# Will this change to a Trainium2 kernel pass its check?

The kernel runs 3 model parts in a row (ditl, mixerb, mamba370) on the 8 cores of one Trainium2 chip. It is written with Tile and Bass and kept as a source tree under src/, which a build step joins into one file. The check builds it, runs it in the instruction-level simulator with the race detector on, and compares the outputs with a reference. The source before the change passes.

## The change

~~~diff
--- a/src/common/exchange.py
+++ b/src/common/exchange.py
@@ -1,6 +1,6 @@
 BUFFER = {
     "mod_a": "mod_all_a", "mod_b": "mod_all_b",
-    "mix_b": "mix_all_b", "mix_a": "mix_all_a",
+    "att_b_0": "part_all_b_0", "att_b_1": "part_all_b_1", "att_a_0": "part_all_a_0", "att_a_1": "part_all_a_1",
     "h2_b": "h2_all_b", "root_b": "root_all_b", "h2_a": "h2_all_a", "root_a": "root_all_a",
     "part_b_0": "part_all_b_0", "part_b_1": "part_all_b_1", "part_a_0": "part_all_a_0", "part_a_1": "part_all_a_1",
     "y0_b": "y0_all_b", "y0_rest": "y0_rest_b", "y0_a": "y0_all_a",
@@ -28,9 +28,9 @@
     def scatter(self, name, mine):
         dims = " ".join("abcd"[: len(mine.shape) - 2])
         self._send(name, mine, rearrange=f"R p S {dims} -> S p R {dims}")
-    def scatter_parts(self, name):
+    def scatter_parts(self, name, mine=None):
         for half in ("_0", "_1"):
-            self.scatter(name + half, self.prog.sb(name + half))
+            self.scatter(name + half, self.prog.sb((mine or name) + half))
     def let_pass(self, buffer):
         nc = self.prog.nc
         nc.gpsimd.keepalive_nop([nc.gpsimd.lower_ap(self.prog.sb(buffer)[:])])
--- a/src/common/memory_map.py
+++ b/src/common/memory_map.py
@@ -59,7 +59,8 @@
 _put("w_q", [128, 8, 128], BF16, "boot", "qkv")
 _put("w_k", [128, 8, 128], BF16, "boot", "qkv")
 _put("w_v", [128, 8, 128], BF16, "boot", "qkv")
-_put("w_o", [128, 8, 1024], BF16, "boot", "proj")
+_put("w_o", [128, 1024], BF16, "boot", "attn")
+_at["next"] += 14_336
 _put("w_up", [128, 8, 512], BF16, "boot", "ffn")
 for _n in "01":
     _put("w_dn_" + _n, [128, 2, 1024], BF16, "boot", "sum0")
@@ -99,7 +100,7 @@
 for _h in "ba":
     _put("hid_" + _h, [128, 4, 256], BF16, "ffn", "sum0", at=_x - 8192 if _h == "b" else None)
     for _n in "01":
-        _put(f"part_{_h}_{_n}", [128, 8, 4, 32], BF16, "ffn", "sum1")
+        _put(f"part_{_h}_{_n}", [128, 8, 4, 32], BF16, "attn", "sum1")
 _put("rows_t", [1, 4, 768], BF16, "proj", "sum0", at=WORK)
 _put("w_up2", [128, 8, 512], BF16, "proj", "ffn", at=BUFFERS["hT"][0])
 _put("pre", [128, 4, 256], F32, "ffn", "ffn", at=BUFFERS["w_q"][0])
@@ -148,7 +149,6 @@
 _put("mod_all_a", [128, 8, 16], F32, "boot", "end", at=164_864)
 _put("mod_all_b", [128, 8, 32], F32, "boot", "end")
 for _h in "ba":
-    _put("mix_all_" + _h, [128, 8, 32], BF16, "boot", "end")
     _put("h2_all_" + _h, [128, 8, 8, 32], BF16, "boot", "sum1")
     for _n in "01":
         _put(f"part_all_{_h}_{_n}", [128, 8, 4, 32], BF16, "boot", "sum1")
--- a/src/common/mlp.py
+++ b/src/common/mlp.py
@@ -20,7 +20,7 @@
         made.append(act.up(nc.scalar.activation(hid[:, m, :], pre[:, m, :], ACTF.Gelu_apprx_tanh, bias=bias[:, m : m + 1])))
     return made
 def down_parts(prog, sec, w, hid, parts, made, groups, free=(), midway=None):
-    nc, pe, act, dve = prog.nc, prog.pe, prog.act, prog.dve
+    nc, pe, act, dve, copied = prog.nc, prog.pe, prog.act, prog.dve, {}
     last = hid.shape[1] - 1
     for m in range(last + 1):
         pe.after(made[m] if made else None)
@@ -41,10 +41,12 @@
             lane.after(ready)
             m_copy = lane.up(nc.vector.tensor_copy(dst, src) if lane is dve else nc.scalar.copy(dst, src))
             sec.free(m_copy, part)
+            copied[bank] = m_copy
             sec.hold(lane, prog.banks.pair(bank // 2))
             if midway and i == len(groups) // 2 - 1:
                 midway()
     sec.hold(pe, hid)
+    return copied
 def rows_of(w):
     return [w[:, m, :] for m in range(w.shape[1])]
 def add_up(prog, sec, out, parts, begun=False):
--- a/src/ditl/attention.py
+++ b/src/ditl/attention.py
@@ -1,5 +1,5 @@
 from concourse import mybir
-from src.common import idle
+from src.common.mlp import down_parts
 from src.ditl import mod, own, qkv
 from src.ditl.config import HALF, ROW_AT
 ALU, ACTF, BF16 = mybir.AluOpType, mybir.ActivationFunctionType, mybir.dt.bfloat16
@@ -7,6 +7,7 @@
 UNITS = [(qt, head) for half in (1, 0) for head in (0, 1) for qt in (2 * half, 2 * half + 1)]
 S_BANKS, ST_BANKS, O_BANKS = (0, 1, 2), (3, 4, 5), (6, 7)
 TURN_AT = 512
+PARTS = ((4, (0, 1)), (3, (2, 3)), (0, (4, 5)), (5, (6, 7)))
 def attend(prog):
     sb, pe, act, dve = prog.sb, prog.pe, prog.act, prog.dve
     with prog.section("attention") as sec:
@@ -29,9 +30,9 @@
         a.scale("b")
         a.exped[2] = mod.rest(prog, sec, a.exped[2])
         a.turn("b")
+        a.project("b")
         a.scores(5, 6, 7)
         a.rows(2)
-        idle.keep_warm(prog, sec, ST_BANKS[0], 1)
         a.exponentials(2)
         a.rows(3, dve)
         a.exponentials(3)
@@ -40,8 +41,9 @@
         a.values(3)
         a.scale("a")
         a.turn("a")
+        a.project("a")
         queries = [a.queries(g) for g in range(4)]
-        sec.hold(pe, *queries, *prog.both("kz"), sb("val"), sb("ident"), sb("neg_max"), *prog.both("probT"), sb("mixed"))
+        sec.hold(pe, *queries, *prog.both("kz"), sb("val"), sb("ident"), sb("neg_max"), *prog.both("probT"), sb("mixed"), sb("w_o"))
         sec.hold(act, *queries, *prog.both("probT"), *prog.banks.pairs)
         sec.hold(dve, sb("stat2"), sb("neg_max"), sb("val"), sb("mixed"), sb("qz_a1"), *prog.banks.pairs)
 class Attention:
@@ -109,5 +111,10 @@
             inst = nc.tensor.transpose(out[:, i, :], sb("mixed")[:, i, :], sb("ident")[:])
         dve.after(pe.up(inst))
         self.sent = dve.up(nc.vector.tensor_copy(dest[:].rearrange("p (b r) t -> p b (r t)", b=2), out))
-        self.sec.free(self.sent, dest)
+    def project(self, half):
+        sb, sec = self.prog.sb, self.sec
+        mix = sb("mixT_" + half)[:].rearrange("p r t -> p (r t)").unsqueeze(1)
+        copied = down_parts(self.prog, sec, [sb("w_o")[:]], mix, self.prog.both("part_" + half), [self.sent], PARTS, free=(None, None, None, self.exped[2]))
+        self.max[3] = copied[0]
+        self.exped[1], self.exped[2], self.exped[3] = (copied[b] for b in (4, 5, 3))
 
--- a/src/ditl/loads.py
+++ b/src/ditl/loads.py
@@ -21,8 +21,8 @@
     mod, w = sb("w_mod_b"), ins["ditl_w_mod"]
     parts = [(mod[:, i : i + 1024], w[:, 2048 + i : 3072 + i]) for i in range(0, 4096, 1024)]
     down = ins["ditl_w_down"]
-    mats = [matrix(sb(n), ins["ditl_" + n][:, :], run=1024) for n in ("w_o", "w_up")]
-    return [(mod, parts)] + mats + [matrix(sb(f"w_dn_{i}"), down[256 * i : 256 * i + 256, :]) for i in range(2)]
+    out = [(mod, parts), (sb("w_o"), [(sb("w_o")[:], ins["ditl_w_o"][:, :])]), matrix(sb("w_up"), ins["ditl_w_up"][:, :], run=1024)]
+    return out + [matrix(sb(f"w_dn_{i}"), down[256 * i : 256 * i + 256, :], run=1024) for i in range(2)]
 def sliced(prog):
     sb, ins, pid = prog.sb, prog.ins, prog.rank["pool"]
     own = [(sb("xo")[32 * i : 32 * i + 32, :], ins["ditl_x"][bass.ds(pid * 32 + 256 * i, 32), :]) for i in range(2)]
@@ -31,5 +31,5 @@
     cores = ("core_a", "core_b", "hbm")
     out = {"ditl_" + n: (None, cores) for n in ("cond", "w_q", "w_k", "w_v", "w_up")}
     out |= {"ditl_" + n: (cores,) for n in ("b_q", "b_k", "b_v", "b_up")}
-    return out | {"ditl_w_mod": (cores, None), "ditl_w_down": (cores, None)}
+    return out | {"ditl_" + n: (cores, None) for n in ("w_mod", "w_o", "w_down")}
 
--- a/src/ditl/plan.py
+++ b/src/ditl/plan.py
@@ -12,7 +12,7 @@
     attention.attend(prog)
     prog.exchange.gather("mod_b", prog.sb("mod_mine_b"))
     for half in "ba":
-        prog.exchange.scatter("mix_" + half, prog.sb("mixT_" + half))
+        prog.exchange.scatter_parts("att_" + half, "part_" + half)
     mod.add_rest(prog)
     own.biases(prog)
 def project(prog):
--- a/src/ditl/proj.py
+++ b/src/ditl/proj.py
@@ -1,6 +1,7 @@
 from concourse import mybir
 from src.common import idle
 from src.common.elementwise import along
+from src.common.mlp import add_up
 from src.common.own_norm import center, deviation, squares
 from src.ditl import fold
 from src.ditl.config import EPS, FT, GATE1, OWN
@@ -15,7 +16,7 @@
         idle.keep_warm(prog, sec, WARM_BANK, 2)
         squares(prog, sec, sb("h2_b")[:], center(prog, sec, sb("h2_b"), sb("x1h_b"), SUM_BANK, rounded))
         complete(prog, sec, "b")
-        sec.hold(pe, sb("w_o"), sb("mix_all_b"), sb("b_o_row"), sb("ones_row"))
+        sec.hold(pe, sb("b_o_row"), sb("ones_row"))
         sec.hold(dve, sb("mod"), sb("xoT"))
 def second(prog):
     sb, pe, dve = prog.sb, prog.pe, prog.dve
@@ -31,24 +32,14 @@
         idle.keep_warm(prog, sec, WARM_BANK, 2)
         deviation(prog, sec, sb("root_a"), range(FT), EPS, SQUARE_BANK, squared, rooted)
         idle.keep_warm(prog, sec, WARM_BANK, 7)
-        sec.hold(pe, sb("w_o"), sb("mix_all_a"), sb("b_o_row"), sb("ones_row"))
+        sec.hold(pe, sb("b_o_row"), sb("ones_row"))
         sec.hold(dve, sb("mod"), sb("xoT"))
 def attend_out(prog, sec, half):
-    nc, pe, w, mix = prog.nc, prog.pe, prog.sb("w_o"), prog.sb("mix_all_" + half)
-    bias, ones = prog.sb("b_o_row"), prog.sb("ones_row")[0:1, 0:OWN]
+    nc, bias, ones = prog.nc, prog.sb("b_o_row"), prog.sb("ones_row")[0:1, 0:OWN]
+    outs = [prog.banks.f32(b)[:, 0 : 4 * OWN] for b in BANKS[half]]
     for i in range(FT):
-        out = prog.banks.f32(BANKS[half][i // 4])[:, i % 4 * OWN : (i % 4 + 1) * OWN]
-        nc.tensor.matmul(out, bias[:, i * 128 : (i + 1) * 128], ones, start=i % 4 == 0, stop=False, skip_group_check=True)
-    done = []
-    for b in range(2):
-        out = prog.banks.f32(BANKS[half][b])
-        for ft in range(4):
-            for s in range(FT):
-                f = (4 * b + ft) * 128
-                inst = nc.tensor.matmul(out[:, ft * OWN : (ft + 1) * OWN], w[:, s, f : f + 128], mix[:, s, :],
-                                        start=False, stop=s == FT - 1, skip_group_check=True)
-        done.append(pe.up(inst))
-    return done
+        nc.tensor.matmul(outs[i // 4][:, i % 4 * OWN : (i % 4 + 1) * OWN], bias[:, i * 128 : (i + 1) * 128], ones, start=i % 4 == 0, stop=False, skip_group_check=True)
+    return [add_up(prog, sec, out, [part], begun=True) for out, part in zip(outs, prog.both("part_all_" + half))]
 def own_of(half):
     return slice(OWN, 2 * OWN) if half == "b" else slice(0, OWN)
 def residual(prog, sec, half, done):
~~~

## Review

The diff replaces the scatter of mixT and the w_o product in proj.py by partial sums sent through part_all buffers. This look asks how memory_map.py places w_o, the part tiles and their neighbours.

~~~text
$ cat -n src/common/memory_map.py | sed -n '1,80p'
1	from concourse import mybir
2	ORDER = (
3	    "boot", "mod", "norm1", "qkv", "attn", "proj", "ffn", "fin",
4	    "tok0", "chan0", "sum0", "tok1", "chan1", "sum1",
5	    "min", "mixing", "mout", "msum", "end",
6	)
7	PHASE = {name: i for i, name in enumerate(ORDER)}
8	F32, BF16 = mybir.dt.float32, mybir.dt.bfloat16
9	SLAB = 212_000
10	BUFFERS = {}
11	_at = {"next": 0}
12	def _put(name, shape, dtype, born, dies, at=None):
13	    size = 4 if dtype == F32 else 2
14	    for d in shape[1:]:
15	        size *= d
16	    off = _at["next"] if at is None else at
17	    BUFFERS[name] = (off, shape, dtype, PHASE[born], PHASE[dies])
18	    _at["next"] = off + size + -size % 32
19	    return _at["next"]
20	_put("ident", [128, 128], BF16, "boot", "end", at=0)
21	_put("zeros", [128, 512], BF16, "boot", "end")
22	_put("steps", [128, 256], BF16, "boot", "end")
23	_put("mask", [128, 128], BF16, "boot", "end")
24	_put("ones", [128, 128], BF16, "boot", "end")
25	_put("td_own", [128, 2, 3, 32], BF16, "boot", "sum1")
26	_put("b_td_own", [1, 2, 32], BF16, "boot", "sum1")
27	_put("b_v", [1, 128], BF16, "boot", "qkv")
28	_put("one", [1, 1], F32, "boot", "end")
29	_put("rms_mine", [128, 32], F32, "sum1", "min")
30	_put("rate", [128, 4], F32, "sum1", "mixing")
31	_put("ones_row", [1, 512], BF16, "boot", "end")
32	_put("vec_a", [14, 128], BF16, "boot", "attn")
33	_put("vec_m", [48, 128], BF16, "boot", "mod")
34	_put("vec_b", [74, 128], BF16, "boot", "attn")
35	_put("col_a", [128, 14], F32, "boot", "end")
36	_put("col_m", [128, 48], F32, "boot", "qkv")
37	_put("col_b", [128, 74], F32, "boot", "end")
38	_put("eps", [128, 2], F32, "boot", "end")
39	_put("power", [128, 2], F32, "boot", "end")
40	_put("heads", [128, 12], BF16, "boot", "end")
41	_put("cond_in", [1, 128], BF16, "boot", "mod")
42	_put("cond", [128, 1], BF16, "mod", "mod")
43	_put("mod_mine_a", [128, 16], F32, "mod", "mod")
44	_put("mod_mine_b", [128, 32], F32, "mod", "mod")
45	_put("mod", [128, 48], F32, "norm1", "end")
46	_put("stat1", [128, 4, 20], F32, "norm1", "norm1")
47	_put("gated", [128, 8], F32, "norm1", "end")
48	_put("shift2", [128, 8], BF16, "proj", "proj")
49	_put("b_up", [128, 4], F32, "proj", "ffn")
50	_put("cen", [128, 8, 32], F32, "proj", "end")
51	_put("sq", [128, 8, 32], BF16, "proj", "end")
52	_put("root_b", [128, 32], F32, "proj", "end")
53	_put("root_a", [128, 32], F32, "proj", "end")
54	_put("stat2", [128, 4], F32, "attn", "attn")
55	_put("neg_max", [128, 8], BF16, "attn", "attn")
56	_put("b_q8", [128, 1], F32, "qkv", "qkv")
57	_put("w_mod_a", [128, 2048], BF16, "boot", "mod", at=11_776)
58	_put("w_mod_b", [128, 4096], BF16, "boot", "mod")
59	_put("w_q", [128, 8, 128], BF16, "boot", "qkv")
60	_put("w_k", [128, 8, 128], BF16, "boot", "qkv")
61	_put("w_v", [128, 8, 128], BF16, "boot", "qkv")
62	_put("w_o", [128, 8, 1024], BF16, "boot", "proj")
63	_put("w_up", [128, 8, 512], BF16, "boot", "ffn")
64	for _n in "01":
65	    _put("w_dn_" + _n, [128, 2, 1024], BF16, "boot", "sum0")
66	for _i in range(2):
67	    _put(f"g_t{_i}", [128, 768], BF16, "boot", "sum1")
68	    _put(f"b_t{_i}", [128, 768], BF16, "boot", "sum1")
69	    _put(f"tu{_i}", [128, 2, 384], BF16, "boot", "sum1")
70	    _put(f"td{_i}", [128, 3, 256], BF16, "boot", "sum1")
71	    _put(f"cu{_i}", [128, 6, 384], BF16, "boot", "sum1")
72	    _put(f"cd{_i}", [128, 3, 768], BF16, "boot", "sum1")
73	_put("w_in", [128, 8, 772], BF16, "boot", "min")
74	_put("w_om", [128, 2, 1024], BF16, "boot", "mout")
75	for _i in range(4):
76	    _x = _put(f"x{_i}", [128, 1024], BF16, "boot", "norm1", at=110_208 if _i == 0 else None)
77	_put("xh", [128, 4, 1024], BF16, "norm1", "norm1")
78	_put("hT", [128, 8, 512], BF16, "norm1", "qkv")
79	WORK = BUFFERS["hT"][0] + 8192
80	for _n in ("b0", "b1", "a0", "a1"):
~~~

The diff moves part_b and part_a tiles to a life from attn to sum1. This look asks which addresses these and the receive buffers take in the second half of memory_map.py.

~~~text
$ cat -n src/common/memory_map.py | sed -n '81,160p'
81	    _put("qz_" + _n, [128, 256], BF16, "boot", "attn")
82	for _n in "01":
83	    _put("kz_" + _n, [128, 512], BF16, "boot", "attn")
84	_put("val", [128, 4, 2, 66], BF16, "boot", "attn")
85	for _i in range(2):
86	    _put(f"probT_{_i}", [128, 4, 256], BF16, "attn", "attn")
87	_put("mixed", [128, 2, 128], BF16, "attn", "attn")
88	_at["next"] = WORK + 11_776
89	_put("xo", [64, 1024], BF16, "boot", "norm1")
90	_put("xoT", [128, 8, 64], F32, "norm1", "proj")
91	for _h in "ba":
92	    _put("mixT_" + _h, [128, 8, 32], BF16, "attn", "proj")
93	    _put("x1_" + _h, [128, 8, 32], F32, "proj", "sum1")
94	    _put("x1h_" + _h, [128, 8, 32], BF16, "proj", "proj")
95	    _put("h2_" + _h, [128, 8, 32], BF16, "proj", "ffn")
96	    _put("y0_" + _h, [128, 8, 32], BF16, "fin", "min")
97	_put("diag", [128, 18, 128], BF16, "boot", "mixing")
98	_put("ub", [128, 4, 260], BF16, "boot", "min")
99	for _h in "ba":
100	    _put("hid_" + _h, [128, 4, 256], BF16, "ffn", "sum0", at=_x - 8192 if _h == "b" else None)
101	    for _n in "01":
102	        _put(f"part_{_h}_{_n}", [128, 8, 4, 32], BF16, "ffn", "sum1")
103	_put("rows_t", [1, 4, 768], BF16, "proj", "sum0", at=WORK)
104	_put("w_up2", [128, 8, 512], BF16, "proj", "ffn", at=BUFFERS["hT"][0])
105	_put("pre", [128, 4, 256], F32, "ffn", "ffn", at=BUFFERS["w_q"][0])
106	_put("y0_rows_b", [128, 2, 1024], BF16, "fin", "tok1", at=BUFFERS["hT"][0])
107	_put("y0_rows_a", [128, 2, 1024], BF16, "fin", "end")
108	_put("ht", [128, 2, 768], BF16, "tok0", "tok1", at=BUFFERS["w_mod_a"][0])
109	_put("u", [128, 3, 768], BF16, "tok0", "sum1")
110	_put("tu_root", [128, 2, 384], BF16, "tok0", "tok1")
111	_put("x1b", [128, 6, 2, 132], BF16, "chan0", "chan1")
112	_put("hidm", [128, 3, 256], BF16, "chan0", "chan1")
113	_put("pre_m", [128, 3, 256], F32, "chan0", "chan1")
114	_put("mean_diag", [128, 2, 128], BF16, "chan0", "chan1")
115	_put("junk", [128, 2, 128], BF16, "chan0", "chan1")
116	_put("wsum", [128, 384], BF16, "fin", "chan1")
117	_put("stat4", [128, 6], F32, "chan0", "chan1")
118	_put("root16", [128, 2], BF16, "chan0", "chan1")
119	_put("b_ch", [128, 3], F32, "fin", "chan1")
120	_put("b_c16", [128, 6], BF16, "fin", "chan1")
121	_at["next"] = WORK + 6144
122	for _i in range(2):
123	    for _n, _f in (("0", 4), ("1", 2)):
124	        _put(f"partm{_i}_{_n}", [128, 8, _f, 32], BF16, f"chan{_i}", f"sum{_i}")
125	_put("x2_own", [128, 6, 32], BF16, "sum0", "sum1")
126	_put("y1", [128, 6, 32], BF16, "sum1", "end")
127	_put("y1_rows", [128, 2, 768], BF16, "min", "end", at=WORK + 3072)
128	_put("stat3", [128, 2, 20], F32, "tok0", "chan1", at=BUFFERS["stat1"][0])
129	_put("uc", [128, 4, 256], BF16, "min", "mixing", at=BUFFERS["w_o"][0])
130	_put("gu", [128, 2, 256], F32, "min", "min")
131	_put("sg", [128, 2, 256], BF16, "min", "mixing")
132	for _n in ("dt_pre", "dt_low", "dt", "neg_run"):
133	    _put(_n, [128, 2, 4], F32, "min", "mixing")
134	_put("a", [128, 2, 4], BF16, "min", "mixing")
135	_put("fade", [128, 4, 384], BF16, "min", "mixing")
136	_put("lf", [128, 4, 384], BF16, "mixing", "mixing")
137	_put("vdt", [128, 2, 256], BF16, "mixing", "mixing")
138	for _n in ("m2", "sqm"):
139	    _put(_n, [128, 2, 256], BF16, "mixing", "mout")
140	for _n, _f in (("0", 5), ("1", 4)):
141	    _put(f"partu_{_n}", [128, 8, _f, 32], BF16, "mout", "msum")
142	_put("rst2", [128, 32], F32, "msum", "msum")
143	_put("tmp2", [128, 8, 32], F32, "msum", "msum")
144	for _n in "01":
145	    _put("y2_" + _n, [128, 4, 32], BF16, "msum", "end")
146	for _n in "01":
147	    _put("y2_row_" + _n, [32, 512], BF16, "msum", "end")
148	_put("mod_all_a", [128, 8, 16], F32, "boot", "end", at=164_864)
149	_put("mod_all_b", [128, 8, 32], F32, "boot", "end")
150	for _h in "ba":
151	    _put("mix_all_" + _h, [128, 8, 32], BF16, "boot", "end")
152	    _put("h2_all_" + _h, [128, 8, 8, 32], BF16, "boot", "sum1")
153	    for _n in "01":
154	        _put(f"part_all_{_h}_{_n}", [128, 8, 4, 32], BF16, "boot", "sum1")
155	_put("y0_all_a", [128, 8, 8, 32], BF16, "boot", "end")
156	_put("y0_all_b", [128, 8, 6, 32], BF16, "boot", "end")
157	_put("y0_rest_b", [128, 8, 2, 32], BF16, "boot", "end")
158	_put("rms_all", [128, 8, 32], F32, "boot", "end")
159	for _n, _f, _g in (("0", 4, 5), ("1", 2, 4)):
160	    _put("partm_all_" + _n, [128, 8, _f, 32], BF16, "boot", "end")
~~~

The diff adds four messages att_b_0 to att_a_1 that share receive buffers with the later part messages. This look asks how exchange.py sends, waits and orders reuse of one buffer.

~~~text
$ cat -n src/common/exchange.py | sed -n '1,80p'
1	BUFFER = {
2	    "mod_a": "mod_all_a", "mod_b": "mod_all_b",
3	    "mix_b": "mix_all_b", "mix_a": "mix_all_a",
4	    "h2_b": "h2_all_b", "root_b": "root_all_b", "h2_a": "h2_all_a", "root_a": "root_all_a",
5	    "part_b_0": "part_all_b_0", "part_b_1": "part_all_b_1", "part_a_0": "part_all_a_0", "part_a_1": "part_all_a_1",
6	    "y0_b": "y0_all_b", "y0_rest": "y0_rest_b", "y0_a": "y0_all_a",
7	    "partm0_0": "partm_all_0", "partm0_1": "partm_all_1", "x2": "x2_all",
8	    "partm1_0": "partm_all_0", "partm1_1": "partm_all_1", "y1": "y1_all",
9	    "rms": "rms_all", "partu_0": "partu_all_0", "partu_1": "partu_all_1",
10	    "y2_0": "y2_all_0", "y2_1": "y2_all_1",
11	}
12	class Exchange:
13	    def __init__(self, prog):
14	        self.prog = prog
15	        self.slot = {name: i for i, name in enumerate(BUFFER)}
16	    def open(self):
17	        outs = [self.prog.sb(name)[:] for name in dict.fromkeys(BUFFER.values())]
18	        return self.prog.tc.collective(replica_groups=[list(range(8))], sems=len(BUFFER), shared_outs=outs)
19	    def attach(self, handle):
20	        self.handle = handle
21	    def _send(self, name, mine, **pattern):
22	        sem, every = self.handle.sems[self.slot[name]], self.prog.sb(BUFFER[name])
23	        inc = self.handle.remote_dma_broadcast_einops(every[:], mine[:], remote_sem=sem, **pattern)
24	        self.handle.wait_inc(sem, inc, acquire=[every[:]])
25	    def gather(self, name, mine):
26	        dims = " ".join("abcd"[: len(mine.shape) - 1])
27	        self._send(name, mine, repeat=f"R p {dims} -> S p R {dims}")
28	    def scatter(self, name, mine):
29	        dims = " ".join("abcd"[: len(mine.shape) - 2])
30	        self._send(name, mine, rearrange=f"R p S {dims} -> S p R {dims}")
31	    def scatter_parts(self, name):
32	        for half in ("_0", "_1"):
33	            self.scatter(name + half, self.prog.sb(name + half))
34	    def let_pass(self, buffer):
35	        nc = self.prog.nc
36	        nc.gpsimd.keepalive_nop([nc.gpsimd.lower_ap(self.prog.sb(buffer)[:])])
37	    def settle(self, queue, loaded):
38	        engine = {"sp": self.prog.nc.sync}[queue]
39	        names = [name for name in dict.fromkeys(BUFFER.values()) if not name.startswith("y2")] + loaded
40	        engine.keepalive_nop([engine.lower_ap(self.prog.sb(name)[:]) for name in names])
~~~

The diff makes down_parts return its copies by bank. This look asks how down_parts picks banks, waits and engines, and how add_up sums the parts.

~~~text
$ cat -n src/common/mlp.py | sed -n '1,80p'
1	from concourse import mybir
2	ALU, ACTF = mybir.AluOpType, mybir.ActivationFunctionType
3	N = 256
4	def up_gelu(prog, sec, w, tiles, hid, bias, banks, scale):
5	    nc, pe, dve = prog.nc, prog.pe, prog.dve
6	    outs, done = [prog.banks.f32(banks[m])[:, 0:N] for m in range(hid.shape[1])], []
7	    for m, out in enumerate(outs):
8	        for k, tile in enumerate(tiles):
9	            inst = nc.tensor.matmul(out, w[:, k, m * 128 : (m + 1) * 128], tile, start=k == 0, stop=k == len(tiles) - 1)
10	        done.append(pe.up(inst))
11	    sec.hold(pe, w)
12	    sec.hold(dve, *(prog.banks.pair(pair) for pair in sorted({b // 2 for b in banks})))
13	    return gelu_scaled(prog, outs, done, scale[0], scale[1], hid, bias)
14	def gelu_scaled(prog, outs, done, factor, pre, hid, bias, first=0):
15	    nc, act, dve = prog.nc, prog.act, prog.dve
16	    made = []
17	    for m, out in enumerate(outs, first):
18	        dve.after(done[m - first])
19	        act.after(dve.up(nc.vector.tensor_tensor(pre[:, m, :], out, factor, ALU.mult)))
20	        made.append(act.up(nc.scalar.activation(hid[:, m, :], pre[:, m, :], ACTF.Gelu_apprx_tanh, bias=bias[:, m : m + 1])))
21	    return made
22	def down_parts(prog, sec, w, hid, parts, made, groups, free=(), midway=None):
23	    nc, pe, act, dve = prog.nc, prog.pe, prog.act, prog.dve
24	    last = hid.shape[1] - 1
25	    for m in range(last + 1):
26	        pe.after(made[m] if made else None)
27	        for i, (bank, tiles) in enumerate(groups):
28	            if m == 0 and i < len(free):
29	                pe.after(free[i])
30	            out = prog.banks.f32(bank)
31	            for k, ft in enumerate(tiles):
32	                inst = nc.tensor.matmul(out[:, k * N : (k + 1) * N], w[m][:, ft * 128 : (ft + 1) * 128], hid[:, m, :],
33	                                        start=m == 0 and k == 0, stop=m == last, skip_group_check=True)
34	            if m < last:
35	                continue
36	            ready = pe.up(inst)
37	            src = out[:, 0 : len(tiles) * N].rearrange("p (f r t) -> p f r t", f=len(tiles), r=8)
38	            part, first = parts[tiles[0] // 4], tiles[0] % 4
39	            dst = part[:, :, first : first + len(tiles), :].rearrange("p r f t -> p f r t")
40	            lane = (dve, act)[bank % 2]
41	            lane.after(ready)
42	            m_copy = lane.up(nc.vector.tensor_copy(dst, src) if lane is dve else nc.scalar.copy(dst, src))
43	            sec.free(m_copy, part)
44	            sec.hold(lane, prog.banks.pair(bank // 2))
45	            if midway and i == len(groups) // 2 - 1:
46	                midway()
47	    sec.hold(pe, hid)
48	def rows_of(w):
49	    return [w[:, m, :] for m in range(w.shape[1])]
50	def add_up(prog, sec, out, parts, begun=False):
51	    nc, pe, at = prog.nc, prog.pe, 0
52	    for part in parts:
53	        view = part[:].rearrange("p s f t -> p s (f t)")
54	        n = view.shape[2]
55	        for s in range(8):
56	            inst = nc.tensor.matmul(out[:, at : at + n], prog.sb("ident")[:], view[:, s], start=s == 0 and not begun, stop=s == 7, skip_group_check=begun)
57	        at += n
58	        m = pe.up(inst)
59	        sec.free(m, part)
60	    sec.free(m, prog.sb("ident"))
61	    return m
~~~

The diff inserts project("b") between turn("b") and scores(5, 6, 7). This look asks which banks the attention steps use and on which increments they wait.

~~~text
$ cat -n src/ditl/attention.py | sed -n '1,80p'
1	from concourse import mybir
2	from src.common import idle
3	from src.ditl import mod, own, qkv
4	from src.ditl.config import HALF, ROW_AT
5	ALU, ACTF, BF16 = mybir.AluOpType, mybir.ActivationFunctionType, mybir.dt.bfloat16
6	X = mybir.AxisListType.X
7	UNITS = [(qt, head) for half in (1, 0) for head in (0, 1) for qt in (2 * half, 2 * half + 1)]
8	S_BANKS, ST_BANKS, O_BANKS = (0, 1, 2), (3, 4, 5), (6, 7)
9	TURN_AT = 512
10	def attend(prog):
11	    sb, pe, act, dve = prog.sb, prog.pe, prog.act, prog.dve
12	    with prog.section("attention") as sec:
13	        a = Attention(prog, sec)
14	        a.scores(0, 1, 2)
15	        v = [qkv.values(prog, sec, 0)]
16	        a.scores(3)
17	        a.rows(0)
18	        v.append(qkv.values(prog, sec, 1))
19	        a.exponentials(0)
20	        a.rows(1)
21	        v.append(qkv.values(prog, sec, 2))
22	        qkv.copy_values(prog, 0, v[1])
23	        a.exponentials(1)
24	        v.append(qkv.values(prog, sec, 3))
25	        a.ready = qkv.copy_values(prog, 1, v[3])
26	        a.scores(4)
27	        a.values(0)
28	        a.values(1)
29	        a.scale("b")
30	        a.exped[2] = mod.rest(prog, sec, a.exped[2])
31	        a.turn("b")
32	        a.scores(5, 6, 7)
33	        a.rows(2)
34	        idle.keep_warm(prog, sec, ST_BANKS[0], 1)
35	        a.exponentials(2)
36	        a.rows(3, dve)
37	        a.exponentials(3)
38	        own.turn(prog, sec, a.filled[3])
39	        a.values(2)
40	        a.values(3)
41	        a.scale("a")
42	        a.turn("a")
43	        queries = [a.queries(g) for g in range(4)]
44	        sec.hold(pe, *queries, *prog.both("kz"), sb("val"), sb("ident"), sb("neg_max"), *prog.both("probT"), sb("mixed"))
45	        sec.hold(act, *queries, *prog.both("probT"), *prog.banks.pairs)
46	        sec.hold(dve, sb("stat2"), sb("neg_max"), sb("val"), sb("mixed"), sb("qz_a1"), *prog.banks.pairs)
47	class Attention:
48	    def __init__(self, prog, sec):
49	        self.prog, self.sec = prog, sec
50	        self.max, self.filled, self.exped, self.valued = {}, {}, {}, {}
51	        self.tiles = 0
52	    def queries(self, group):
53	        return self.prog.sb(f"qz_{'ba'[group // 2]}{group % 2}")
54	    def scores(self, *units):
55	        prog, nc, sb, pe, dve = self.prog, self.prog.nc, self.prog.sb, self.prog.pe, self.prog.dve
56	        for u in units:
57	            (qt, head), out = UNITS[u], prog.banks.f32(S_BANKS[u % 3])
58	            pe.after(self.max.get(u - 3), self.filled.get((u - 3) // 2))
59	            m = pe.up(nc.tensor.matmul(out, self.queries(u // 2)[:, qt % 2 * 128 : (qt % 2 + 1) * 128], sb(f"kz_{head}")[:], start=True, stop=True))
60	            dve.after(m)
61	            self.max[u] = dve.up(nc.vector.tensor_reduce(sb("neg_max")[:, u : u + 1], out, X, ALU.max, negate=True))
62	    def rows(self, group, lane=None):
63	        prog, nc, sb, pe, lane = self.prog, self.prog.nc, self.prog.sb, self.prog.pe, lane or self.prog.act
64	        at, bank = ROW_AT[group % 2], prog.banks.f32(S_BANKS[(2 * group + 1) % 3])
65	        pe.after(self.max[2 * group + 1])
66	        for i in range(2):
67	            u = 2 * group + i
68	            inst = nc.tensor.matmul(bank[at : at + 1, i * 128 : (i + 1) * 128], sb("neg_max")[:, u : u + 1], sb("ident")[:], start=True, stop=True)
69	        lane.after(pe.up(inst))
70	        dst, src = self.queries(group)[at : at + 1, :], bank[at : at + 1, 0:HALF]
71	        self.filled[group] = lane.up(nc.scalar.copy(dst, src) if lane is prog.act else nc.vector.tensor_copy(dst, src))
72	    def exponentials(self, group):
73	        prog, nc, sb, pe, act, head = self.prog, self.prog.nc, self.prog.sb, self.prog.pe, self.prog.act, group % 2
74	        prob = sb(f"probT_{head}")
75	        pe.after(self.filled[group])
76	        for pair in range(2):
77	            n = self.tiles
78	            self.tiles += 1
79	            out = prog.banks.f32(ST_BANKS[n % 3])
80	            pe.after(self.exped.get(n - 3))
~~~

The diff uses self.sent, self.max and self.exped in project. This look asks how the rest of the Attention class sets and reads them.

~~~text
$ cat -n src/ditl/attention.py | sed -n '81,115p'
81	            for i in range(2):
82	                kt = 2 * pair + i
83	                inst = nc.tensor.matmul(out[:, i * HALF : (i + 1) * HALF], sb(f"kz_{head}")[:, kt * 128 : (kt + 1) * 128], self.queries(group)[:],
84	                                        start=True, stop=True)
85	            act.after(pe.up(inst), self.valued.get(group - 2))
86	            self.exped[n] = act.up(nc.scalar.activation(prob[:, 2 * pair : 2 * pair + 2, :].rearrange("p k q -> p (k q)"), out, ACTF.Exp))
87	    def values(self, group):
88	        prog, nc, sb, pe, head = self.prog, self.prog.nc, self.prog.sb, self.prog.pe, group % 2
89	        prob = sb(f"probT_{head}")
90	        pe.after(self.exped[2 * group + 1], self.ready, self.sent if group == 2 else None)
91	        for i in range(2):
92	            out = prog.banks.f32(O_BANKS[i])[:, head * 66 : head * 66 + 65]
93	            for kt in range(4):
94	                inst = nc.tensor.matmul(out, prob[:, kt, i * 128 : (i + 1) * 128], sb("val")[:, kt, head, 0:65], start=kt == 0, stop=kt == 3)
95	        self.valued[group] = pe.up(inst)
96	    def scale(self, half):
97	        prog, nc, sb, dve = self.prog, self.prog.nc, self.prog.sb, self.prog.dve
98	        out = prog.banks.wide(O_BANKS[0] // 2, 132).rearrange("p b (h e) -> p b h e", h=2)
99	        inv = sb("stat2")[:].rearrange("p (b h) -> p b h", b=2)
100	        dve.after(self.valued[1 if half == "b" else 3])
101	        dve.after(dve.up(nc.vector.reciprocal(inv, out[:, :, :, 64])))
102	        self.scaled = dve.up(nc.vector.tensor_tensor(sb("mixed")[:].rearrange("p b (h e) -> p b h e", h=2), out[:, :, :, 0:64],
103	                                                     inv.unsqueeze(3).to_broadcast([128, 2, 2, 64]), ALU.mult))
104	    def turn(self, half):
105	        prog, nc, sb, pe, dve = self.prog, self.prog.nc, self.prog.sb, self.prog.pe, self.prog.dve
106	        dest, out = sb("mixT_" + half), prog.banks.pair(O_BANKS[0] // 2)[:].bitcast(BF16).rearrange("p (b c) -> p b c", b=2)[:, :, TURN_AT : TURN_AT + 128]
107	        pe.after(self.scaled)
108	        for i in range(2):
109	            inst = nc.tensor.transpose(out[:, i, :], sb("mixed")[:, i, :], sb("ident")[:])
110	        dve.after(pe.up(inst))
111	        self.sent = dve.up(nc.vector.tensor_copy(dest[:].rearrange("p (b r) t -> p b (r t)", b=2), out))
112	        self.sec.free(self.sent, dest)
~~~

The diff replaces the scatter of mixT by scatter_parts in plan.py. This look asks for the order of sections and messages there.

~~~text
$ cat -n src/ditl/plan.py | sed -n '1,60p'
1	from src.common import consts
2	from src.ditl import attention, ffn, finish, mod, norm1, own, proj, qkv
3	def modulate(prog):
4	    mod.first(prog)
5	    prog.exchange.gather("mod_a", prog.sb("mod_mine_a"))
6	    consts.columns(prog, "m", 7)
7	    mod.add_ones(prog)
8	def begin(prog):
9	    norm1.normalize(prog)
10	    qkv.project(prog)
11	def attend(prog):
12	    attention.attend(prog)
13	    prog.exchange.gather("mod_b", prog.sb("mod_mine_b"))
14	    for half in "ba":
15	        prog.exchange.scatter("mix_" + half, prog.sb("mixT_" + half))
16	    mod.add_rest(prog)
17	    own.biases(prog)
18	def project(prog):
19	    exchange, sb = prog.exchange, prog.sb
20	    proj.first(prog)
21	    exchange.gather("h2_b", sb("h2_b"))
22	    proj.second(prog)
23	    for name in ("root_b", "h2_a", "root_a"):
24	        exchange.gather(name, sb(name))
25	def feed_forward(prog):
26	    sb, exchange = prog.sb, prog.exchange
27	    ffn.both(prog, "b")
28	    exchange.scatter_parts("part_b")
29	    ffn.up(prog, "a")
30	    ffn.down(prog, "a", 0)
31	    consts.columns(prog, "b", 7)
32	    finish.finish(prog, "b")
33	    exchange.gather("y0_b", sb("y0_b")[:, 0:6, :])
~~~

The diff replaces the w_o matmuls in proj.py by add_up. This look asks which banks and waits the projection uses before and after.

~~~text
$ cat -n src/ditl/proj.py | sed -n '1,80p'
1	from concourse import mybir
2	from src.common import idle
3	from src.common.elementwise import along
4	from src.common.own_norm import center, deviation, squares
5	from src.ditl import fold
6	from src.ditl.config import EPS, FT, GATE1, OWN
7	from src.ditl.mod import view
8	ALU = mybir.AluOpType
9	BANKS = {"b": (0, 1), "a": (4, 6)}
10	SUM_BANK, SQUARE_BANK, WARM_BANK = 2, 3, 5
11	def first(prog):
12	    sb, pe, dve = prog.sb, prog.pe, prog.dve
13	    with prog.section("proj_b") as sec:
14	        rounded = residual(prog, sec, "b", attend_out(prog, sec, "b"))
15	        idle.keep_warm(prog, sec, WARM_BANK, 2)
16	        squares(prog, sec, sb("h2_b")[:], center(prog, sec, sb("h2_b"), sb("x1h_b"), SUM_BANK, rounded))
17	        complete(prog, sec, "b")
18	        sec.hold(pe, sb("w_o"), sb("mix_all_b"), sb("b_o_row"), sb("ones_row"))
19	        sec.hold(dve, sb("mod"), sb("xoT"))
20	def second(prog):
21	    sb, pe, dve = prog.sb, prog.pe, prog.dve
22	    with prog.section("proj_a") as sec:
23	        done = attend_out(prog, sec, "a")
24	        rooted = deviation(prog, sec, sb("root_b"), range(FT), EPS, SQUARE_BANK)
25	        fold.scale(prog, sec)
26	        rounded = residual(prog, sec, "a", done)
27	        fold.bias(prog, sec)
28	        centered = center(prog, sec, sb("h2_a"), sb("x1h_a"), SUM_BANK, rounded)
29	        squared = squares(prog, sec, sb("h2_a")[:], centered)
30	        complete(prog, sec, "a")
31	        idle.keep_warm(prog, sec, WARM_BANK, 2)
32	        deviation(prog, sec, sb("root_a"), range(FT), EPS, SQUARE_BANK, squared, rooted)
33	        idle.keep_warm(prog, sec, WARM_BANK, 7)
34	        sec.hold(pe, sb("w_o"), sb("mix_all_a"), sb("b_o_row"), sb("ones_row"))
35	        sec.hold(dve, sb("mod"), sb("xoT"))
36	def attend_out(prog, sec, half):
37	    nc, pe, w, mix = prog.nc, prog.pe, prog.sb("w_o"), prog.sb("mix_all_" + half)
38	    bias, ones = prog.sb("b_o_row"), prog.sb("ones_row")[0:1, 0:OWN]
39	    for i in range(FT):
40	        out = prog.banks.f32(BANKS[half][i // 4])[:, i % 4 * OWN : (i % 4 + 1) * OWN]
41	        nc.tensor.matmul(out, bias[:, i * 128 : (i + 1) * 128], ones, start=i % 4 == 0, stop=False, skip_group_check=True)
42	    done = []
43	    for b in range(2):
44	        out = prog.banks.f32(BANKS[half][b])
45	        for ft in range(4):
46	            for s in range(FT):
47	                f = (4 * b + ft) * 128
48	                inst = nc.tensor.matmul(out[:, ft * OWN : (ft + 1) * OWN], w[:, s, f : f + 128], mix[:, s, :],
49	                                        start=False, stop=s == FT - 1, skip_group_check=True)
50	        done.append(pe.up(inst))
51	    return done
52	def own_of(half):
53	    return slice(OWN, 2 * OWN) if half == "b" else slice(0, OWN)
54	def residual(prog, sec, half, done):
55	    nc, sb, dve, mod = prog.nc, prog.sb, prog.dve, view(prog)
56	    x1, x1h = sb("x1_" + half), sb("x1h_" + half)
57	    for b in range(2):
58	        tiles = slice(4 * b, 4 * b + 4)
59	        att = prog.banks.f32(BANKS[half][b])[:, 0:128].rearrange("p (f t) -> p f t", f=4)
60	        dve.after(done[b])
61	        dve.after(dve.up(nc.vector.tensor_tensor(x1[:, tiles, :], att, along(mod[:, GATE1, tiles], OWN), ALU.mult)))
62	        rounded = dve.up(nc.vector.tensor_tensor(x1h[:, tiles, :], x1[:, tiles, :], sb("xoT")[:, tiles, own_of(half)], ALU.add))
63	    sec.hold(dve, *(prog.banks.pair(b // 2) for b in BANKS[half]))
64	    return rounded
65	def complete(prog, sec, half):
66	    x1, dve = prog.sb("x1_" + half), prog.dve
67	    sec.free(dve.up(prog.nc.vector.tensor_tensor(x1[:], x1[:], prog.sb("xoT")[:, :, own_of(half)], ALU.add)), x1)
~~~

Hazards to close: part tiles over x1 to xh; reuse of part_all buffers; bank reuse in attention. Where does the library define remote_dma_broadcast_einops, wait_inc and the collective handle, which decide when a sent tile may be rewritten?

~~~text
$ grep -rnE 'remote_dma_broadcast_einops|def wait_inc|def collective|shared_outs|class .*Collective' lib/concourse
(library or docs, not printed)
~~~

What does this passage of tile.py say of reuse of a shared buffer and of the sent tile?

~~~text
$ cat -n lib/concourse/tile.py | sed -n '630,708p'
(library or docs, not printed)
~~~

The project steps depend on what mod.rest returns as the new exped[2] and which bank it uses. Which bank and lane does mod.rest use, and when is that bank free?

~~~text
$ cat -n src/ditl/mod.py | sed -n '1,60p'
1	from concourse import mybir
2	from src.common import idle
3	ALU, X = mybir.AluOpType, mybir.AxisListType.X
4	BANK, COND_BANK = 6, 4
5	REST_BANK = 5
6	FIRST = {"a": 0, "b": 16}
7	def project(prog, sec):
8	    nc, sb, pe, act = prog.nc, prog.sb, prog.pe, prog.act
9	    w, cond, mine, ps = sb("w_mod_a"), sb("cond"), sb("mod_mine_a"), prog.banks.f32(BANK)
10	    idle.table(prog, "silu")
11	    row, col = sb("cond_in"), prog.banks.f32(COND_BANK)[:, 0:1]
12	    m = pe.up(nc.tensor.matmul(col, row[:], sb("ones_row")[0:1, 0:1], start=True, stop=True))
13	    sec.free(m, row, sb("ones_row"))
14	    act.after(m)
15	    m = act.up(nc.scalar.activation(cond[:], col, mybir.ActivationFunctionType.Silu))
16	    sec.free(m, prog.banks.pair(COND_BANK // 2))
17	    pe.after(m)
18	    for g in range(mine.shape[1]):
19	        inst = nc.tensor.matmul(ps[:, g : g + 1], w[:, g * 128 : (g + 1) * 128], cond[:], start=True, stop=True)
20	    m = pe.up(inst)
21	    sec.free(m, w, cond)
22	    act.after(m)
23	    m = act.up(nc.scalar.copy(mine[:], ps[:, 0 : mine.shape[1]]))
24	    sec.free(m, mine, prog.banks.pair(BANK // 2))
25	    idle.table(prog, "exp")
26	def rest(prog, sec, free):
27	    nc, sb = prog.nc, prog.sb
28	    prog.pe.after(free)
29	    w, cond, mine, ps = sb("w_mod_b"), sb("cond"), sb("mod_mine_b"), prog.banks.f32(REST_BANK)
30	    for g in range(mine.shape[1]):
31	        inst = nc.tensor.matmul(ps[:, g : g + 1], w[:, g * 128 : (g + 1) * 128], cond[:], start=True, stop=True)
32	    m = prog.pe.up(inst)
33	    sec.free(m, w, cond)
34	    prog.act.after(m)
35	    m = prog.act.up(nc.scalar.copy(mine[:], ps[:, 0 : mine.shape[1]]))
36	    sec.free(m, mine)
37	    return m
38	def add_up(prog, sec, part):
39	    nc, sb, dve = prog.nc, prog.sb, prog.dve
40	    every, first = sb("mod_all_" + part), FIRST[part]
41	    out = sb("mod")[:, first : first + every.shape[2]]
42	    dve.after(dve.up(nc.vector.tensor_reduce(out, every[:].rearrange("p r g -> p g r"), X, ALU.add)))
43	    m = dve.up(nc.vector.tensor_tensor(out, out, sb("col_m")[:, first : first + every.shape[2]], ALU.add))
44	    sec.free(m, every, sb("col_m"), sb("mod"))
45	    return m
46	def first(prog):
47	    with prog.section("mod_a") as sec:
48	        project(prog, sec)
49	def add_rest(prog):
50	    with prog.section("mod_sum") as sec:
51	        add_up(prog, sec, "b")
52	def add_ones(prog):
53	    nc, col, pool = prog.nc, prog.sb("col_m"), prog.pool
54	    with prog.section("mod_ones") as sec:
55	        for c in (1, 4):
56	            m = pool.up(nc.gpsimd.tensor_scalar(col[:, 8 * c : 8 * c + 8], col[:, 8 * c : 8 * c + 8], 1.0, None, ALU.add))
57	        sec.free(m, col)
58	def view(prog):
59	    return prog.sb("mod")[:].rearrange("p (c t) -> p c t", c=6)
~~~

mod.rest uses bank 5 with an act copy. Reuse of the receive buffers of part_b and part_a depends on what the feed-forward reads before it writes. What does ffn.py wait for before its down parts?

~~~text
$ cat -n src/ditl/ffn.py | sed -n '1,40p'
1	from concourse import mybir
2	from src.common import idle
3	from src.common.mlp import down_parts, rows_of, up_gelu
4	from src.common.elementwise import along
5	from src.ditl.config import FT, OWN
6	ALU = mybir.AluOpType
7	UP_BANKS, DOWN = (0, 1, 2, 3), ((4, (0, 1)), (5, (2, 3)), (6, (4, 5)), (7, (6, 7)))
8	def both(prog, half):
9	    with prog.section("ffn_" + half) as sec:
10	        _down(prog, sec, half, _up(prog, sec, half))
11	def up(prog, half):
12	    with prog.section("ffn_up_" + half) as sec:
13	        _up(prog, sec, half)
14	def down(prog, half, step):
15	    with prog.section(f"ffn_down_{half}{step}") as sec:
16	        _down(prog, sec, half, None, DOWN[step : step + 1])
17	def _up(prog, sec, half):
18	    sb, h2, hid, root = prog.sb, prog.sb("h2_all_" + half), prog.sb("hid_" + half), prog.sb("root_all_" + half)
19	    idle.table(prog, "gelu")
20	    made = up_gelu(prog, sec, sb("w_up2"), [h2[:, :, ft, :] for ft in range(FT)], hid, sb("b_up")[:], UP_BANKS,
21	                   scale=(root[:].rearrange("p r t -> p (r t)"), sb("pre")))
22	    sec.hold(prog.act, hid, sb("b_up"), sb("pre"))
23	    sec.hold(prog.dve, root, sb("pre"))
24	    sec.hold(prog.pe, h2)
25	    return made
26	def _down(prog, sec, half, made, groups=DOWN):
27	    nc, sb, pool = prog.nc, prog.sb, prog.pool
28	    hid, x1 = sb("hid_" + half), sb("x1_" + half)
29	    w = prog.both("w_dn")
30	    down_parts(prog, sec, rows_of(w[0]) + rows_of(w[1]), hid, prog.both("part_" + half), made, groups)
31	    sec.hold(prog.pe, *w)
32	    if groups[-1] == DOWN[-1]:
33	        m = pool.up(nc.gpsimd.tensor_tensor(x1[:], x1[:], along(sb("gated")[:], OWN), ALU.add))
34	        sec.free(m, x1, sb("gated"))
~~~

ffn.py reads h2_all before it writes part tiles. Open are the limits on sems and sends, whether the reshaped mixT view counts as a whole tile, and the tolerance. Does the changed kernel pass the check?

## Verdict

1. The change multiplies each core's mixT by its 128 rows of w_o in attention, scatters bf16 partial sums, and adds them in proj.py.
2. PSUM: project("b") uses banks 4, 3, 0, 5. values(0) and values(1) waited for exped[1] and exped[3]; exponentials(1) waited for filled[1] on bank 0; free gives exped[2] of mod.rest on bank 5. scores(6) and exponentials 4, 5, 6 then wait for the copies. Before project("a"), rows(3) waits for max[7], and values(2) and values(3) for exped[5] and exped[7]. Closed.
3. SBUF: the part tiles, from 112,256 to 122,496, lie over x and xh, which end in norm1. w_o keeps 2,048 + 14,336 = 16,384 bytes. Closed.
4. Receive buffers: a peer's ffn partials need h2 from this core; its DVE work follows add_up on part_all (residual waits for done). Closed for both halves.
5. Source tiles: without local_sem Tile tracks the send, so the rewrite in ffn waits. Closed.
6. Values: layouts and the order of cores agree; bf16 partials likely stay in tolerance. Open with little weight: that tolerance, 28 sems instead of 26, and the reshaped mixT view. The outcome is likely a pass.

Forecast: passes.

## The check

~~~text
tile_stack_ditl_mixerb_mamba370.py: 49 modules, 1926 lines
Relative error of output 0 in the simulator: 2.447e-03
Relative error of output 1 in the simulator: 4.921e-03
Relative error of output 2 in the simulator: 6.466e-03
1 passed
~~~

## What the pass rests on

The check passed, with relative errors 2.447e-03, 4.921e-03 and 6.466e-03, so the points left open did not make it fail. The next patch takes away the mark that scores(6) waits for before it writes bank 0. Does the race detector then report that matmul against the DVE copy of bank 0?

After project("b") fills bank 0, DVE copies it into part_b_1. scores(5, 6, 7) follows on PE, and unit 6 writes bank 0 after waiting for self.max[3]. The line self.max[3] = copied[0] turns that mark into the copy's own. Without it, unit 6 waits for the older maximum of unit 3, already reached, and no wait on PE between the projection and unit 6 covers the copy. The matmul of scores can overwrite bank 0 while DVE reads it, which should end as a data race.

~~~diff
--- a/src/ditl/attention.py
+++ b/src/ditl/attention.py
@@ -115,6 +115,5 @@
         sb, sec = self.prog.sb, self.sec
         mix = sb("mixT_" + half)[:].rearrange("p r t -> p (r t)").unsqueeze(1)
         copied = down_parts(self.prog, sec, [sb("w_o")[:]], mix, self.prog.both("part_" + half), [self.sent], PARTS, free=(None, None, None, self.exped[2]))
-        self.max[3] = copied[0]
         self.exped[1], self.exped[2], self.exped[3] = (copied[b] for b in (4, 5, 3))
 
~~~

The build succeeds and the simulator stops with a RaceCondition in attention: the PE matmul of scores unit 6 in PSUM bank 0 against the DVE tensor_copy of down_parts that reads this bank.

~~~text
tile_stack_ditl_mixerb_mamba370.py: 49 modules, 1925 lines
E   concourse.bass_interp.WorkerRaceCondition: Worker process crashed during simulation: 1 (exit code 1), 2 (exit code 1), 3 (exit code 1), 4 (exit code 1), 5 (exit code 1), 6 (exit code 1), 7 (exit code 1), 8 (exit code 1)
E   Worker 1 raised bass_rust.PsumBankConflict: PSUM bank conflict (core 0): DVE READ(pair0) and the earlier PE WRITE(pair0) both use PSUM bank 0, partitions 0-31, and nothing orders them: the earlier instruction is PE instruction #191 and engine DVE is only synchronized with PE instructions through #187. Two engines may not access one 2048-byte PSUM bank within the same 32-partition quadrant at the same time, reads included and whether or not their bytes overlap (here partitions 0-127 on PE and 0-127 on DVE): the bank is one single-ported RAM per partition and the hardware does not arbitrate. On trn2 the NEFF runs to completion and NRT reports TRAINIUM_NC_ERROR_TYPE_PSUM_COLLISION (NRT_EXEC_COMPLETED_WITH_ERR, code 1004), a colliding read can return corrupted data and a colliding Activation or DVE write is mostly dropped; measured for every pairing of a PE write, an Activation read or write and a DVE read or write in one block, clean across quadrants and across banks. Order the two with a semaphore wait, or put them on different banks. (neuron-cc's scheduler fences such pairs, in a 
E   Prior Instruction I-768 :  PE Matmult wait:S[lane_act]>=26 out=[dt.float32@pair0_set:[[1024, 128], [1, 512]]] in=[dt.bfloat16@timed_kernel/kz_1_165_set:[[512, 128], [1, 512]], dt.bfloat16@timed_kernel/qz_a1_163_set:[[256, 128], [1, 128]]] start_tensor_calc=True stop_tensor_calc=True tile_size=(128, 128) tile_position=(0, 0)  update:S[lane_pe]++1 layer=timed_kernel
E   Current Instruction I-755 : DVE TensorCopy wait:S[lane_pe]>=31 out=[dt.bfloat16@timed_kernel/part_b_1_186_set:[[1024, 128], [32, 2], [128, 8], [1, 32]]] in=[dt.float32@pair0_set:[[1024, 128], [1, 512]]]  update:S[lane_dve]++1 layer=timed_kernel
E   Prior WRITE AP: PhysicalAccessPattern(ap=[[1024, 128], [1, 512]], offset=0, dtype=dt.float32, dynamic_ap_info=None, memref='pair0', memsetref='pair0_set', shape_register=None, bass_ap=None)
E   Current READ AP: PhysicalAccessPattern(ap=[[1024, 128], [1, 512]], offset=0, dtype=dt.float32, dynamic_ap_info=None, memref='pair0', memsetref='pair0_set', shape_register=None, bass_ap=None)
E   Prior Instruction Traceback:
E     File "test_sim_stack_ditl_mixerb_mamba370.py", line 1161, in test_tile_stack_ditl_mixerb_mamba370
E       _rtest()
E     File "test_sim_stack_ditl_mixerb_mamba370.py", line 867, in test_tile_stack_ditl_mixerb_mamba370
E       _ret = tile_stack_ditl_mixerb_mamba370_kernel(tc, ins, outs)
E     File "src/main.py:8, in tile_stack_ditl_mixerb_mamba370_kernel
E       schedule__run(tc, ins, outs)
E     File "src/schedule.py:27, in schedule__run
E       ditl_plan__attend(prog)
E     File "src/ditl/plan.py:12, in ditl_plan__attend
E       ditl_attention__attend(prog)
E     File "src/ditl/attention.py:34, in ditl_attention__attend
E       a.scores(5, 6, 7)
E     File "src/ditl/attention.py:61, in scores
E       m = pe.up(nc.tensor.matmul(out, self.queries(u // 2)[:, qt % 2 * 128 : (qt % 2 + 1) * 128], sb(f"kz_{head}")[:], start=True, stop=True))
E   Current Instruction Traceback:
E     File "test_sim_stack_ditl_mixerb_mamba370.py", line 1161, in test_tile_stack_ditl_mixerb_mamba370
E       _rtest()
E     File "test_sim_stack_ditl_mixerb_mamba370.py", line 867, in test_tile_stack_ditl_mixerb_mamba370
E       _ret = tile_stack_ditl_mixerb_mamba370_kernel(tc, ins, outs)
E     File "src/main.py:8, in tile_stack_ditl_mixerb_mamba370_kernel
E       schedule__run(tc, ins, outs)
E     File "src/schedule.py:27, in schedule__run
E       ditl_plan__attend(prog)
E     File "src/ditl/plan.py:12, in ditl_plan__attend
E       ditl_attention__attend(prog)
E     File "src/ditl/attention.py:33, in ditl_attention__attend
E       a.project("b")
E     File "src/ditl/attention.py:117, in project
E       copied = common_mlp__down_parts(self.prog, sec, [sb("w_o")[:]], mix, self.prog.both("part_" + half), [self.sent], ditl_attention__PARTS, free=(None, None, None, self.exped[2]))
E     File "src/common/mlp.py:42, in common_mlp__down_parts
E       m_copy = lane.up(nc.vector.tensor_copy(dst, src) if lane is dve else nc.scalar.copy(dst, src))
E   (The other workers' errors are in this exception's `raised`, and on stderr.)
1 failed
~~~

## Why

In src/ditl/attention.py, project("b") fills PSUM bank 0 and down_parts has DVE copy it into part_b_1. The change stores the mark of that copy in self.max[3], so PE waits for it on lane_dve before scores unit 6 writes bank 0. With that line removed, all eight workers crashed, and worker 1 reported a PsumBankConflict of this matmul with this copy. The runs do not isolate the other orders, such as the reuse of the part_all buffers or the waits on banks 3, 4 and 5.

In the source before the change and in the version that passed, PE waited for the mark of the last earlier reader of bank 0 before unit 6 wrote it; the version that left out the wait for the copy failed.

Read before the verdict: src/common/memory_map.py:1-80, src/common/memory_map.py:81-160, src/common/exchange.py:1-80, src/common/mlp.py:1-80, src/ditl/attention.py:1-80, src/ditl/attention.py:81-115, src/ditl/plan.py:1-60, src/ditl/proj.py:1-80, lib/concourse/tile.py:630-708, src/ditl/mod.py:1-60, src/ditl/ffn.py:1-40.
